# Will this change to a Trainium2 kernel pass its check?

The kernel runs 3 model parts in a row (bitnet, griffin, tinyllama) on the 8 cores of one Trainium2 chip. It is written with Tile and Bass and kept as a source tree under src/, which a build step joins into one file. The check builds it, runs it in the instruction-level simulator with the race detector on, and compares the outputs with a reference. The source before the change passes.

## The change

~~~diff
--- a/src/bitnet/config.py
+++ b/src/bitnet/config.py
@@ -17,7 +17,7 @@
 def model_chunks(chunks, tokens=slice(None)):
     first = [[(2 * r + i, chunks[i][:, r, tokens]) for r in range(8)] for i in (0, 1)]
     return first + [[(16 + a, chunks[2][:, a, tokens]) for a in range(4)]]
-def hidden_chunks(chunks, rest_slot=1):
-    first = [[(8 * i + r, chunks[i][:, r, :]) for r in range(8)] for i in (0, 1, 2)]
-    return first + [[(24 + a, chunks[3][:REST_ROWS, 2 * a + rest_slot, :]) for a in range(4)]]
+def hidden_chunks(chunks):
+    full = [[(8 * i + r, chunks[i][:, r, :]) for r in range(8)] for i in (0, 1, 2)]
+    return [[(24 + a, chunks[3][:REST_ROWS, 2 * a + 1, :]) for a in range(4)]] + full
 
--- a/src/bitnet/ffn.py
+++ b/src/bitnet/ffn.py
@@ -69,8 +69,9 @@
         k.nc.vector.tensor_tensor(y[i][:], outputs[i].view, x1[i][:], op=OP.add)
         done(i, y)
     def halves(n):
-        half, view = k.tile(f"b_hidh{n}"), chunks[n][:]
-        if n == 3:
+        i = (3, 0, 1, 2)[n]
+        half, view = k.tile(f"b_hidh{i}"), chunks[i][:]
+        if i == 3:
             half, view = half[:REST_ROWS], chunks[3][:REST_ROWS, 1:9, :].rearrange("p (a b) t -> p a b t", b=2)[:, :, 0, :]
         take_half(k, half[:], view)
         return [(t, half[:, j, :]) for j, (t, _) in enumerate(hidden_chunks(chunks)[n])]
--- a/src/griffin/branches.py
+++ b/src/griffin/branches.py
@@ -7,9 +7,11 @@
     v.tensor_scalar(acc[0][:], wide[:, 0:T], tap(0), None, op0=OP.mult)
     for j in (1, 2):
         v.scalar_tensor_tensor(acc[j][:], wide[:, j : j + T], tap(j), acc[j - 1][:], op0=OP.mult, op1=OP.add)
-    for out in (mine, acc[3]):
+    def last(out):
         v.scalar_tensor_tensor(out[:], wide[:, 3 : 3 + T], tap(3), acc[2][:], op0=OP.mult, op1=OP.add)
-    return acc[3]
+        return out
+    last(mine)
+    return lambda: last(acc[3])
 def branches(k, ex, gathered, chunks, rstd, wu, wy):
     nc, (first, rest) = k.nc, chunk_sources(chunks)
     outputs = [Output(k.arena.bank("uy")[:, 0:T], w, OWN_COLUMNS[i]) for w in (wu, wy) for i in range(2)]
@@ -28,6 +30,7 @@
         nc.scalar.activation(wide[i][:, 3 : 3 + T], a[:], AF.Identity, bias=k.vectors("griffin_b_u", i))
         own.append(convolve(k, i, wide[i], mine))
         ex.gather(gathered[i][:], mine[:])
+    own = [make() for make in own]
     for i in range(2):
         outputs[2 + i].add(k, rest, True)
         a = k.tile(f"g_side_in{i}")
--- a/src/griffin/layer.py
+++ b/src/griffin/layer.py
@@ -5,7 +5,7 @@
 from src.common.warm import keep_warm
 from src.griffin import branches, ffn, gates
 from src.griffin.config import D
-from src.windows import IN_DOWN2, IN_GATES, IN_OUT2, IN_PROJECT, IN_UP2
+from src.windows import IN_DOWN2, IN_GATES, IN_PROJECT, IN_UP2
 def run(k, y0, handover, prepared, between, outs, send_piece, send_next):
     w, x = k.stream, [y0[i][:, 0:256] for i in range(2)]
     gathered = [k.tile(f"g_u{i}") for i in range(2)]
@@ -22,8 +22,7 @@
     with exchange(k, [*z, *outs]) as ex:
         gates.recurrence(k, ex, z, gathered, w["g_wr"], w["g_wi"], own_u, side, prepared)
         send_piece(ex, 1)
-    w.window(IN_OUT2, z[1][:, 0, :])
-    keep_warm(k, 7.0)
+    keep_warm(k, 8.5)
     handover = HandOver(k, ("g_x1_mine", "g_sq1_", "g_x1g", "g_row1", "g_rows1"), 2)
     with exchange(k, [*handover.outs, *outs]) as ex:
         x1 = ffn.output_projection(k, ex, handover, z, w["g_wo"], x)
--- a/src/windows.py
+++ b/src/windows.py
@@ -1,16 +1,15 @@
 from src.common.base import BF, F32
 START, QUERY = 0, 1
-AFTER_KEYS, AFTER_MIX, IN_UP, IN_DOWN, IN_BRANCHES, IN_GATES, IN_OUT2, IN_UP2, IN_DOWN2, IN_PROJECT = range(2, 12)
+AFTER_KEYS, AFTER_MIX, IN_UP, IN_DOWN, IN_BRANCHES, IN_GATES, IN_UP2, IN_DOWN2, IN_PROJECT = range(2, 11)
 WINDOWS = [
     ["b_wkv"],
     ["b_wq", "b_wo"],
     ["b_wg"],
     ["b_wu"],
-    ["b_wd", "g_wu", "g_wy"],
-    ["g_wo"],
-    ["g_wr", "g_wi"],
-    ["g_wg", "g_wup:1"],
-    ["g_wup:3"],
+    ["b_wd", "g_wu", "g_wy", "g_wo"],
+    ["g_wr"],
+    ["g_wi", "g_wg:2"],
+    ["g_wg:2", "g_wup"],
     ["g_wd", "t_wq"],
     ["t_wk", "t_wv"],
     ["t_kp_raw", "t_vp_raw", "t_wo"],
~~~

## Review

Nothing has been printed yet beyond the change itself, which moves weights between windows, removes IN_OUT2, reorders hidden chunks and delays a convolution. Which files make up src/, and where are the windows and their weights likely to be read?

~~~text
$ wc -l src/*
    1 src/NAME
   37 src/banks.py
   29 src/bitnet/angles.py
   69 src/bitnet/attend.py
   22 src/bitnet/config.py
   63 src/bitnet/embed.py
   79 src/bitnet/ffn.py
   91 src/bitnet/layer.py
   74 src/bitnet/plan.py
   55 src/bitnet/qkv.py
   32 src/bitnet/result.py
   49 src/bitnet/weights.py
   35 src/bitnet/wo.py
  206 src/build.py
   42 src/common/arena.py
   14 src/common/base.py
   32 src/common/consts.py
   41 src/common/exchange.py
   19 src/common/gated.py
   25 src/common/handover.py
   26 src/common/kernel.py
   21 src/common/linear.py
   53 src/common/norms.py
    7 src/common/outputs.py
   10 src/common/rope.py
   30 src/common/section.py
    6 src/common/softmax.py
   59 src/common/stream.py
   16 src/common/transpose.py
   40 src/common/vectors.py
   11 src/common/warm.py
   37 src/griffin/branches.py
   10 src/griffin/config.py
   50 src/griffin/ffn.py
   53 src/griffin/gates.py
   45 src/griffin/layer.py
   47 src/griffin/plan.py
   17 src/griffin/result.py
   11 src/griffin/weights.py
   20 src/inputs.py
    5 src/main.py
   49 src/schedule.py
   15 src/tinyllama/angles.py
   81 src/tinyllama/attend.py
   25 src/tinyllama/cache.py
   13 src/tinyllama/config.py
   16 src/tinyllama/layer.py
   39 src/tinyllama/plan.py
   44 src/tinyllama/qkv.py
   17 src/tinyllama/weights.py
   28 src/tinyllama/wo.py
   18 src/windows.py
 1934 total
~~~

The list showed src/windows.py with 18 lines and src/common/stream.py with 59 lines. How does stream.py turn a window into memory, waits and queues, and what does it do with the suffixes such as ":2"?

~~~text
$ cat -n src/common/stream.py | sed -n '1,59p'
1	from src.common.base import BF, P
2	RING = 40
3	def weight_plan(name, tiles, columns, parts, born, dies):
4	    return [(f"{name}_{i}", [P, n, columns], BF, born, dies) for i, (_, n) in enumerate(cut(tiles, parts))]
5	def landed_plan(windows: dict):
6	    return [(f"landed{n}", [1, 8], dtype, 0, 99) for n, dtype in windows.items()]
7	def cut(tiles, parts):
8	    step = -(-tiles // parts)
9	    return [(first, min(step, tiles - first)) for first in range(0, tiles, step)]
10	class Weight:
11	    def __init__(self, tiles, step):
12	        self.tiles, self.step = tiles, step
13	    def __call__(self, tile, columns=slice(None)):
14	        return self.tiles[tile // self.step][:, tile % self.step, columns]
15	class Stream:
16	    def __init__(self, k, loads, windows):
17	        self.k, self.done, self.count = k, {}, 0
18	        self.sems = [k.tc.alloc_semaphore(f"stream{i}") for i in range(RING)]
19	        self.loads, self.windows = dict(loads), windows
20	        assert set(self.loads) == {n.partition(":")[0] for w in windows for n in w}
21	    def issue(self, tile, pairs, reads=()):
22	        k, sem = self.k, self.sems[self.count % RING]
23	        self.count += 1
24	        with k.tc.tile_critical(name=f"load{self.count}", done={(sem, 16 * len(pairs)): [t[:] for t in (tile, *reads)]}):
25	            for out, in_ in pairs:
26	                k.nc.sync.dma_start(out=out, in_=in_).then_inc(sem, 16)
27	    def load(self, item):
28	        name, _, count = item.partition(":")
29	        makers = self.loads[name](self.k)
30	        weight = self.done.setdefault(name, Weight([], 0))
31	        first = len(weight.tiles)
32	        for i in range(first, first + int(count) if count else len(makers)):
33	            tile = self.k.tile(f"{name}_{i}")
34	            self.issue(tile, makers[i](tile))
35	            weight.tiles.append(tile)
36	            weight.step = weight.tiles[0].shape[1]
37	    def window(self, n, after=None):
38	        if after is not None:
39	            tile = self.k.tile(f"landed{n}")
40	            self.k.nc.sync.dma_start(out=tile[:], in_=after[0:1, 0:8])
41	        for item in self.windows[n]:
42	            self.load(item)
43	    def __getitem__(self, name: str):
44	        return self.done[name]
45	def by_rows(pieces, parts, pattern="(k p) c -> p k c", **sizes):
46	    views = [(at, v.rearrange(pattern, **(sizes or dict(p=P))), v.shape[1]) for at, v in pieces]
47	    def part(first, n):
48	        return lambda tile: [(tile[:, :, at : at + width], v[:, first : first + n, :]) for at, v, width in views]
49	    return [part(first, n) for first, n in cut(views[0][1].shape[1], parts)]
50	def sliced(weight, parts):
51	    return lambda k: by_rows([(0, k.ins[weight][:, :])], parts)
52	def grouped(weight, group, parts):
53	    def load(k):
54	        view = k.ins[weight].rearrange("(r p i) c -> p r (i c)", p=P, i=group)
55	        ranks = view.shape[1]
56	        def part(first, n):
57	            return lambda tile: [(tile[:].rearrange("p (r i) c -> p r (i c)", i=group), view[:, first : first + n])]
58	        return [part(first, n) for first, n in cut(ranks, parts)]
59	    return load
~~~

The list placed the windows in src/windows.py. Which weights does each window hold before the change, and how is a window number mapped to a list entry?

~~~text
$ cat -n src/windows.py | sed -n '1,18p'
1	from src.common.base import BF, F32
2	START, QUERY = 0, 1
3	AFTER_KEYS, AFTER_MIX, IN_UP, IN_DOWN, IN_BRANCHES, IN_GATES, IN_OUT2, IN_UP2, IN_DOWN2, IN_PROJECT = range(2, 12)
4	WINDOWS = [
5	    ["b_wkv"],
6	    ["b_wq", "b_wo"],
7	    ["b_wg"],
8	    ["b_wu"],
9	    ["b_wd", "g_wu", "g_wy"],
10	    ["g_wo"],
11	    ["g_wr", "g_wi"],
12	    ["g_wg", "g_wup:1"],
13	    ["g_wup:3"],
14	    ["g_wd", "t_wq"],
15	    ["t_wk", "t_wv"],
16	    ["t_kp_raw", "t_vp_raw", "t_wo"],
17	]
18	LANDED = {n: BF for n in range(AFTER_KEYS, len(WINDOWS))} | {n: F32 for n in (IN_UP, IN_BRANCHES, IN_UP2)}
~~~

The stream lines showed a ring of 40 semaphores, items with a count suffix, and one small anchor transfer on nc.sync for each window that is called with after; windows.py gave the old window contents. Hazards to weigh: early weights overwriting live bytes, ring reuse, the landed data types. Which births and deaths does the Griffin plan give the moved weights?

~~~text
$ cat -n src/griffin/plan.py | sed -n '1,47p'
1	from src.common.base import BF, F32, P
2	from src.common.norms import rstd_plan
3	from src.common.stream import weight_plan
4	from src.griffin.config import OWN, OWN_HIDDEN, T
5	TWO, FOUR = range(2), range(4)
6	PLAN = [
7	    *weight_plan("g_wu", 16, OWN, 2, 2, 6),
8	    *weight_plan("g_wy", 16, OWN, 2, 2, 6),
9	    *weight_plan("g_wr", 16, OWN, 2, 3, 7),
10	    *weight_plan("g_wi", 16, OWN, 2, 3, 7),
11	    *weight_plan("g_wo", 16, OWN, 2, 3, 8),
12	    *weight_plan("g_wg", 16, OWN_HIDDEN, 4, 4, 9),
13	    *weight_plan("g_wup", 16, OWN_HIDDEN, 4, 5, 9),
14	    *weight_plan("g_wd", 32, OWN, 4, 5, 10),
15	    ("g_rate", [P, 2], F32, 3, 7),
16	    ("g_half_b", [P, 4], F32, 3, 7),
17	    *[(f"g_table{i}", [P, 1], F32, 6, 9) for i in range(2)],
18	    *[(f"g_x_mine{i}", [P, T], BF, 5, 6) for i in TWO],
19	    *[(f"g_sq{i}", [P, T], BF, 5, 6) for i in TWO],
20	    *[(f"g_x{i}", [P, 8, T], BF, 5, 6) for i in TWO],
21	    ("g_row", [1, T], F32, 5, 6),
22	    ("g_rows", [8, T], F32, 5, 6),
23	    *rstd_plan("g_n1", T, 6, 6),
24	    *[(f"g_side_in{i}", [P, T], F32, 6, 6) for i in TWO],
25	    *[(f"g_side{i}", [P, T], F32, 6, 7) for i in TWO],
26	    *[(f"g_u_in{i}", [P, T], F32, 6, 6) for i in TWO],
27	    *[(f"g_wide{i}", [P, T + 3], F32, 6, 6) for i in TWO],
28	    *[(f"g_conv{i}_{j}", [P, T], F32, 6, 7) for i in TWO for j in FOUR],
29	    *[(f"g_u_mine{i}", [P, T], BF, 6, 7) for i in TWO],
30	    *[(f"g_u{i}", [P, 8, T], BF, 6, 7) for i in TWO],
31	    *[(f"g_{n}{i}", [P, T], F32, 7, 7) for i in TWO for n in ("tr", "ti", "keep", "k2", "root", "g1", "feed", "trail")],
32	    *[(f"g_z_mine{i}", [P, T], BF, 7, 8) for i in TWO],
33	    *[(f"g_z{i}", [P, 8, T], BF, 7, 8) for i in TWO],
34	    *[(f"g_x1_{i}", [P, T], F32, 8, 10) for i in TWO],
35	    *[(f"g_x1_mine{i}", [P, T], BF, 8, 9) for i in TWO],
36	    *[(f"g_sq1_{i}", [P, T], BF, 8, 8) for i in TWO],
37	    *[(f"g_x1g{i}", [P, 8, T], BF, 8, 9) for i in TWO],
38	    ("g_row1", [1, T], F32, 8, 9),
39	    ("g_rows1", [8, T], F32, 8, 9),
40	    *rstd_plan("g_n2", T, 9, 9),
41	    *[(f"g_h_{n}{i}", [P, T], F32, 9, 9) for n in "abc" for i in FOUR],
42	    *[(f"g_hid_mine{i}", [P, T], BF, 9, 10) for i in FOUR],
43	    *[(f"g_hid{i}", [P, 8, T], BF, 9, 10) for i in FOUR],
44	    ("g_y", [P, 2, T], BF, 10, 12),
45	    ("g_y_mine", [P, 2, OWN], BF, 11, 12),
46	    ("g_y_all", [P, 8, 2, OWN], BF, 11, 13),
47	]
~~~

The Griffin plan was asked for its births and deaths. How does src/common/arena.py place a planned tile in SBUF, and does it check overlap by birth and death?

~~~text
$ cat -n src/common/arena.py | sed -n '1,42p'
1	from src.common.base import BF, F32, P, size_of
2	LIMIT = 207 * 1024
3	BANK_BYTES = 2048
4	class Entry:
5	    def __init__(self, name, shape, dtype, born, dies):
6	        self.name, self.shape, self.dtype, self.born, self.dies = name, list(shape), dtype, born, dies
7	        size = size_of(dtype)
8	        for n in shape[1:]:
9	            size *= n
10	        self.size = -(-size // 32) * 32
11	        self.offset = None
12	def place(entries: list[Entry], limit: int = LIMIT) -> int:
13	    top, done = 0, []
14	    for e in sorted(entries, key=lambda e: (-e.size, e.born, e.name)):
15	        spot = 0
16	        for other in sorted((o for o in done if o.born <= e.dies and e.born <= o.dies), key=lambda o: o.offset):
17	            if other.offset - spot >= e.size:
18	                break
19	            spot = max(spot, other.offset + other.size)
20	        e.offset = spot
21	        done.append(e)
22	        top = max(top, spot + e.size)
23	    assert top <= limit, f"SBUF plan needs {top} bytes a partition, {limit} are there"
24	    return top
25	class Arena:
26	    def __init__(self, sbuf, psum, entries: list[tuple], banks: dict[str, tuple]):
27	        self.sbuf, self.psum, self.banks, self.uses = sbuf, psum, banks, {}
28	        self.entries = {e[0]: Entry(*e) for e in entries}
29	        assert len(self.entries) == len(entries), "two entries of one name"
30	        self.top = place(list(self.entries.values()))
31	    def tile(self, name: str):
32	        e = self.entries.pop(name)
33	        return self.sbuf.tile(e.shape, e.dtype, name=name, tag=name, offset=e.offset)
34	    def bank(self, name: str, dtype=F32):
35	        n = self.uses[name] = self.uses.get(name, -1) + 1
36	        bank = self.banks[name][n % len(self.banks[name])]
37	        shape = [P, BANK_BYTES // size_of(dtype)]
38	        return self.psum.tile(shape, dtype, name=f"{name}_{n}", tag=f"{name}_{bank}", offset=bank * BANK_BYTES)
39	    def half(self, name: str):
40	        return self.bank(name, BF)
41	def usage(entries) -> list[int]:
42	    return [sum(e.size for e in entries if e.born <= s <= e.dies) for s in range(14)]
~~~

The plan lines showed births for the moved weights at steps 3 to 5, and the place function keeps apart tiles whose steps meet. How does src/bitnet/ffn.py use hidden_chunks, halves and the hidden tiles?

~~~text
$ cat -n src/bitnet/ffn.py | sed -n '1,79p'
1	from src.bitnet.config import OWN_HIDDEN, REST, REST_AT, REST_ROWS, T, hidden_chunks, model_chunks
2	from src.bitnet.embed import take_half
3	from src.bitnet.wo import own_outputs, project_own
4	from src.common.base import AF, OP, P
5	from src.common.gated import Job, run
6	from src.common.linear import Output
7	from src.common.stream import Weight
8	def rest_weights(k, wg, wu):
9	    tiles = [k.tile(f"b_wr_{i}") for i in range(5)]
10	    for tile, gate, lift in zip(tiles, wg.tiles, wu.tiles):
11	        k.nc.gpsimd.memset(tile[:, :, REST:REST_AT], 0.0)
12	        for at, source in ((0, gate), (REST_AT, lift)):
13	            k.nc.gpsimd.tensor_copy(tile[:, :, at : at + REST], source[:, :, OWN_HIDDEN - REST :])
14	    return Weight(tiles, 4)
15	def clear_rests(k, gathered):
16	    k.nc.vector.memset(gathered[3][32:REST_AT], 0.0)
17	def activate(r3):
18	    def steps(s, job, ready):
19	        nc, (a, b, c, mine) = s.k.nc, job.tiles
20	        n = job.rows
21	        s.wait(nc.scalar, *ready)
22	        relu = s.signal(nc.scalar.activation(a[:n], job.gate_view, AF.Relu), "act")
23	        s.wait(nc.scalar, relu)
24	        square = s.signal(nc.scalar.activation(b[:n], a[:n], AF.Square), "act")
25	        s.wait(nc.vector, *ready)
26	        scaled = s.signal(nc.vector.tensor_tensor(c[:n], job.lift_view, r3[:n], op=OP.mult), "dve")
27	        s.wait(nc.vector, square, scaled)
28	        return s.signal(nc.vector.tensor_tensor(mine[:n], b[:n], c[:n], op=OP.mult), "dve")
29	    return steps
30	def make_job(k, i, gate, lift, sources, banks, views=None, rows=P):
31	    tiles = [k.tile(name) for name in (*(f"b_h_{n}{i}" for n in "abc"), f"b_hid_mine{i}")]
32	    job = Job(gate, lift, sources, tiles, banks)
33	    job.gate_view, job.lift_view = views or (gate.view, lift.view)
34	    job.rows = rows
35	    return job
36	def up(k, ex, gathered, chunks, rstd, wg, wu, wr):
37	    nc, sources = k.nc, model_chunks(chunks)
38	    def pair(i):
39	        banks = [k.arena.bank("gu") for _ in range(2)]
40	        return banks, [Output(bank[:, 0:T], w, slice(i, 3 * P, 3)) for bank, w in zip(banks, (wg, wu))]
41	    bank = k.arena.bank("rest")
42	    last = Output(bank[:REST_ROWS, 0:T], wr, slice(0, REST_ROWS))
43	    banks0, first = pair(0)
44	    for out in (last, *first):
45	        out.add(k, sources[0], False)
46	    left = sources[1] + sources[2]
47	    rstd.totals()
48	    for out in (last, *first):
49	        out.add(k, left, True)
50	    r3, lift = rstd.spread(), k.tile("b_h_d3")
51	    nc.scalar.copy(lift[:REST], last.view[REST_AT:REST_ROWS])
52	    jobs = [
53	        make_job(k, 3, last, None, None, [bank], (last.view[0:REST], lift[:REST]), REST),
54	        make_job(k, 0, *first, None, banks0),
55	    ]
56	    for i in (1, 2):
57	        banks, outputs = pair(i)
58	        jobs.append(make_job(k, i, *outputs, sources[0] + left, banks))
59	    run(k, "b_up", jobs, activate(r3), [*wg.tiles, *wu.tiles, *chunks, r3, lift])
60	    mine = jobs[0].tiles[3][:REST]
61	    ex.gather(gathered[3][0:REST, 1:9, :], mine)
62	    ex.gather(gathered[3][REST_AT:REST_ROWS, 0:8, :], mine)
63	    for i in range(3):
64	        ex.gather(gathered[i][:], jobs[1 + i].tiles[3][:])
65	def down(k, chunks, weights, x1, done):
66	    y = []
67	    def finish(i):
68	        y.append(k.tile(f"b_y{i}"))
69	        k.nc.vector.tensor_tensor(y[i][:], outputs[i].view, x1[i][:], op=OP.add)
70	        done(i, y)
71	    def halves(n):
72	        half, view = k.tile(f"b_hidh{n}"), chunks[n][:]
73	        if n == 3:
74	            half, view = half[:REST_ROWS], chunks[3][:REST_ROWS, 1:9, :].rearrange("p (a b) t -> p a b t", b=2)[:, :, 0, :]
75	        take_half(k, half[:], view)
76	        return [(t, half[:, j, :]) for j, (t, _) in enumerate(hidden_chunks(chunks)[n])]
77	    outputs = own_outputs(k, weights, "down")
78	    project_own(k, outputs, hidden_chunks(chunks), halves, 3, finish)
79	    return y
~~~

BitNet's feed-forward file was asked for its hidden tiles. Which lines of src/ call window, issue, hidden_chunks, rest_slot, take_half, or name IN_OUT2 and landed tiles?

~~~text
$ grep -rnE '\.window\(|\.issue\(|hidden_chunks|rest_slot|take_half|IN_OUT2|landed|LANDED|convolve|b_hidh' src
src/griffin/layer.py:8:from src.windows import IN_DOWN2, IN_GATES, IN_OUT2, IN_PROJECT, IN_UP2
src/griffin/layer.py:18:    w.window(IN_GATES, gathered[1][:, 0, :])
src/griffin/layer.py:25:    w.window(IN_OUT2, z[1][:, 0, :])
src/griffin/layer.py:32:    w.window(IN_UP2, handover.rows)
src/griffin/layer.py:38:    w.window(IN_DOWN2, hidden[3][:, 0, :])
src/griffin/layer.py:44:    w.window(IN_PROJECT, gathered[:, 0, 0, :])
src/griffin/branches.py:4:def convolve(k, i, wide, mine):
src/griffin/branches.py:29:        own.append(convolve(k, i, wide[i], mine))
src/windows.py:3:AFTER_KEYS, AFTER_MIX, IN_UP, IN_DOWN, IN_BRANCHES, IN_GATES, IN_OUT2, IN_UP2, IN_DOWN2, IN_PROJECT = range(2, 12)
src/windows.py:18:LANDED = {n: BF for n in range(AFTER_KEYS, len(WINDOWS))} | {n: F32 for n in (IN_UP, IN_BRANCHES, IN_UP2)}
src/schedule.py:10:from src.common.stream import Stream, landed_plan
src/schedule.py:21:from src.windows import LANDED, WINDOWS
src/schedule.py:22:PLAN = [*consts.PLAN, *warm.PLAN, *landed_plan(LANDED), *vectors.plan(VECTOR_ROWS), *BITNET, *GRIFFIN, *TINYLLAMA]
src/common/stream.py:5:def landed_plan(windows: dict):
src/common/stream.py:6:    return [(f"landed{n}", [1, 8], dtype, 0, 99) for n, dtype in windows.items()]
src/common/stream.py:34:            self.issue(tile, makers[i](tile))
src/common/stream.py:39:            tile = self.k.tile(f"landed{n}")
src/common/vectors.py:19:        k.stream.issue(self.rows, pairs)
src/common/vectors.py:21:        k.stream.issue(self.short, [(self.short[:], view)])
src/tinyllama/angles.py:6:    k.stream.issue(row, [(row[:, i, at : at + 32], k.ins[name][:, :]) for i, name in enumerate(names) for at in (0, 32)])
src/tinyllama/layer.py:7:    x = qkv.take_half(k, gathered)
src/tinyllama/attend.py:73:    k.stream.issue(v_row, [(v_row[:].rearrange("o b e -> o (b e)"), v[:])], [v])
src/tinyllama/qkv.py:11:def take_half(k, gathered):
src/bitnet/config.py:20:def hidden_chunks(chunks, rest_slot=1):
src/bitnet/config.py:22:    return first + [[(24 + a, chunks[3][:REST_ROWS, 2 * a + rest_slot, :]) for a in range(4)]]
src/bitnet/layer.py:17:    k.stream.window(START)
src/bitnet/layer.py:19:    k.stream.window(QUERY)
src/bitnet/layer.py:41:    embed.take_half(k, half[:], hT)
src/bitnet/layer.py:65:    w.window(IN_DOWN, hidden[2][:, 0, :])
src/bitnet/layer.py:74:    w.window(IN_BRANCHES, handover.rows)
src/bitnet/layer.py:79:    k.stream.window(AFTER_KEYS, raw[:, 0, :])
src/bitnet/layer.py:84:    k.stream.window(AFTER_MIX, chunks[2][:, 0, :])
src/bitnet/layer.py:90:    k.stream.window(IN_UP, handover.rows)
src/bitnet/plan.py:67:    *[(f"b_hidh{i}", [P, 8, HALF], BF, 5, 5) for i in THREE],
src/bitnet/plan.py:68:    ("b_hidh3", [P, 4, HALF], BF, 5, 5),
src/bitnet/ffn.py:1:from src.bitnet.config import OWN_HIDDEN, REST, REST_AT, REST_ROWS, T, hidden_chunks, model_chunks
src/bitnet/ffn.py:2:from src.bitnet.embed import take_half
src/bitnet/ffn.py:72:        half, view = k.tile(f"b_hidh{n}"), chunks[n][:]
src/bitnet/ffn.py:75:        take_half(k, half[:], view)
src/bitnet/ffn.py:76:        return [(t, half[:, j, :]) for j, (t, _) in enumerate(hidden_chunks(chunks)[n])]
(47 lines in all)
~~~

The lines of ffn.py showed that chunk 3 is gathered first, in two parts, and that project_own receives hidden_chunks, halves and the number 3. How does src/bitnet/wo.py use that number, the halves and the start and stop marks?

~~~text
$ cat -n src/bitnet/wo.py | sed -n '1,35p'
1	from src.bitnet.config import HALF, T, TWO, model_chunks
2	from src.bitnet.embed import take_half
3	from src.common.base import OP, P
4	from src.common.linear import Output
5	COLUMNS = (slice(0, TWO, 2), slice(1, TWO, 2), slice(TWO, TWO + P))
6	def own_outputs(k, weights, name):
7	    return [Output(k.arena.bank(name)[:, 0:width], weights, c) for c, width in zip(COLUMNS, (T, T, HALF))]
8	def project_own(k, outputs, chunks, halves, early, done):
9	    half = []
10	    for n in range(early):
11	        for out in outputs[:2]:
12	            out.add(k, chunks[n], False)
13	        half.append(halves(n))
14	        outputs[2].add(k, half[n], False)
15	    half += [halves(n) for n in range(early, len(chunks))]
16	    rest = [s for c in chunks[early:] for s in c]
17	    for i in (0, 1):
18	        outputs[i].add(k, rest, True)
19	        done(i)
20	    outputs[2].add(k, [s for h in half[early:] for s in h], True)
21	    done(2)
22	def output_projection(k, ex, handover, chunks, weights, xT):
23	    x1 = []
24	    def done(i):
25	        x1.append(k.tile(f"b_x1_{i}"))
26	        k.nc.vector.tensor_tensor(x1[i][:], outputs[i].view, xT[i][:], op=OP.add)
27	        handover.send(ex, i, x1[i][:], k.vectors("bitnet_g_m3") if i == 2 else k.vectors("bitnet_g_m", i), k.consts.ones[:])
28	    def halves(n):
29	        half = k.tile(f"b_mixh{n}")
30	        take_half(k, half[:], chunks[n])
31	        return [(tile, half[:, j, :]) for j, (tile, _) in enumerate(model_chunks(chunks)[n])]
32	    outputs = own_outputs(k, weights, "wo")
33	    project_own(k, outputs, model_chunks(chunks), halves, 2, done)
34	    handover.send_squares(ex)
35	    return x1
~~~

The project_own call was to be followed into wo.py. How does src/common/linear.py set the start and stop marks and pick weight rows when a chunk of fewer rows comes first?

~~~text
$ cat -n src/common/linear.py | sed -n '1,21p'
1	class Output:
2	    def __init__(self, view, weights, columns, fresh=True):
3	        self.view, self.weights, self.columns, self.started = view, weights, columns, not fresh
4	        self.shared = view.shape[-1] * 2 <= 512
5	    def add(self, k, sources, last):
6	        for n, (tile, moving) in enumerate(sources):
7	            stop = last and n == len(sources) - 1
8	            weights = self.weights(tile, self.columns)[: moving.shape[0]]
9	            inst = k.nc.tensor.matmul(self.view, weights, moving, start=not self.started, stop=stop, skip_group_check=self.shared)
10	            self.started = True
11	        return inst
12	def project(k, view, weights, columns, sources):
13	    Output(view, weights, columns).add(k, sources, True)
14	def waves(k, outputs, chunks, early, done):
15	    for sources in chunks[:early]:
16	        for out in outputs:
17	            out.add(k, sources, False)
18	    rest = [s for sources in chunks[early:] for s in sources]
19	    for i, out in enumerate(outputs):
20	        out.add(k, rest, True)
21	        done(i)
~~~

In wo.py the first three chunks go one by one to outputs 0 and 1 and halves, the fourth closes with stop; linear.py cuts the weights to the rows of the moving side. What tiles does src/common/vectors.py plan and issue, and how many loads of the ring?

~~~text
$ cat -n src/common/vectors.py | sed -n '1,40p'
1	from src.common.base import BF, F32, P
2	from src.common.transpose import transpose
3	def plan(rows: int) -> list[tuple]:
4	    return [
5	        ("vector_rows", [P, 2 * P], BF, 0, 3),
6	        ("vector_single", [1, P], BF, 0, 3),
7	        ("vectors", [P, 2, rows], F32, 3, 99),
8	    ]
9	class Vectors:
10	    def __init__(self, k, sources: list, single):
11	        self.at, at, pairs = {}, 0, []
12	        self.rows = k.tile("vector_rows")
13	        for names, view in sources:
14	            pairs.append((self.rows[at : at + len(names), :], view))
15	            self.at.update({name: at + n for n, name in enumerate(names)})
16	            at += len(names)
17	        name, view = single
18	        self.at[name] = at
19	        k.stream.issue(self.rows, pairs)
20	        self.short = k.tile("vector_single")
21	        k.stream.issue(self.short, [(self.short[:], view)])
22	        self.count = at + 1
23	    def turn(self, k):
24	        self.columns = k.tile("vectors")
25	        assert self.columns.shape[2] == self.count, self.count
26	        bank = k.arena.half("vec")
27	        ps, single = bank[:, 0:64].rearrange("p (i n) -> p i n", i=2), bank[:, 64:65]
28	        n = self.count - 1
29	        for i in range(2):
30	            transpose(k, ps[:, i, 0:n], self.rows[0:n, i::2])
31	        transpose(k, single, self.short[:])
32	        k.nc.vector.tensor_copy(self.columns[:, :, 0:n], ps[:, :, 0:n])
33	        k.nc.vector.tensor_copy(self.columns[:, 0, n : n + 1], single)
34	    def __call__(self, name: str, i: int = 0):
35	        at = self.at[name]
36	        return self.columns[:, i, at : at + 1]
37	    def both(self, name: str):
38	        return self.columns[:, :, self.at[name]]
39	def row_of(view):
40	    return view.rearrange("(o c) -> o c", o=1)
~~~

The vectors file was asked for its plan and issues. At lines 76 to 91 of src/bitnet/layer.py, what runs before and after the window IN_UP?

~~~text
$ cat -n src/bitnet/layer.py | sed -n '76,91p'
76	def run(k, after_keys, meanwhile):
77	    x, gain, table, mask = load(k)
78	    hT, rstd, raw = keys_and_values(k, x, gain)
79	    k.stream.window(AFTER_KEYS, raw[:, 0, :])
80	    own = embed.load_own_input(k)
81	    after_keys()
82	    queries, tables = query_heads(k, hT, rstd, table, mask)
83	    chunks = attention(k, queries, tables, raw)
84	    k.stream.window(AFTER_MIX, chunks[2][:, 0, :])
85	    xT = embed.turn_own_input(k, *own)
86	    k.vectors.turn(k)
87	    handover = HandOver(k, ("b_x1_mine", "b_sq", "b_x1g", "b_row", "b_rows"), 3)
88	    with exchange(k, handover.outs) as ex:
89	        x1 = wo.output_projection(k, ex, handover, chunks, k.stream["b_wo"], xT)
90	    k.stream.window(IN_UP, handover.rows)
91	    return feed_forward(k, x1, handover, meanwhile)
~~~

vector_rows dies at step 3 and is turned before IN_UP. Still open: ring reuse. In src/bitnet/weights.py, how many loads do the BitNet weights make, as a part of what sets the ring positions of the later loads?

~~~text
$ cat -n src/bitnet/weights.py | sed -n '1,49p'
1	from src.bitnet.config import OWN_HIDDEN, REST, REST_AT, SHARED, TILES, TWO
2	from src.common.base import P
3	from src.common.stream import by_rows
4	def keys_values(k):
5	    def pairs(tile):
6	        names = ("bitnet_w_k", "bitnet_w_v")
7	        return [(tile[:, s], k.ins[n].rearrange("(p k) c -> p k c", k=TILES)) for s, n in enumerate(names)]
8	    return [pairs]
9	def own_columns(k, w):
10	    return [(0, w[:, k.rank.own(TWO)]), (TWO, w[:, k.rank.shared(P, SHARED)])]
11	def model_columns(weight, parts, **how):
12	    return lambda k: by_rows(own_columns(k, k.ins[weight]), parts, **how)
13	def model_rows(weight, parts):
14	    def load(k):
15	        w = k.ins[weight]
16	        main = w[0:SHARED, :].rearrange("(r p i) c -> p r (i c)", p=P, i=2)
17	        rest = w[SHARED:, :].rearrange("(a p) c -> p a c", p=P)
18	        def part(first, n):
19	            return lambda tile: [(tile[:].rearrange("p (r i) c -> p r (i c)", i=2), main[:, first : first + n])]
20	        step = 8 // parts
21	        return [part(r, step) for r in range(0, 8, step)] + [lambda tile: [(tile[:], rest)]]
22	    return load
23	def hidden_rows(weight):
24	    def load(k):
25	        columns = own_columns(k, k.ins[weight])
26	        def full(i):
27	            def pairs(tile):
28	                for at, w in columns:
29	                    rows = w.rearrange("(r q) c -> r q c", q=OWN_HIDDEN)[:, 0 : 3 * P, :]
30	                    yield tile[:, :, at : at + w.shape[1]], rows.rearrange("r (p i) c -> i p r c", i=3)[i]
31	            return lambda tile: list(pairs(tile))
32	        def rest(tile):
33	            k.nc.gpsimd.memset(tile[32:REST_AT], 0.0)
34	            out = []
35	            for b in range(2):
36	                for at, w in columns:
37	                    rows = w.rearrange("(a b q) c -> b q a c", b=2, q=OWN_HIDDEN)[b, 3 * P :]
38	                    out.append((tile[b * REST_AT : b * REST_AT + REST, :, at : at + w.shape[1]], rows))
39	            return out
40	        return [full(i) for i in range(3)] + [rest]
41	    return load
42	LOADS = [
43	    ("b_wkv", keys_values),
44	    ("b_wq", model_columns("bitnet_w_q", 4, pattern="(p k) c -> p k c", k=TILES)),
45	    ("b_wo", model_columns("bitnet_w_o", 4)),
46	    ("b_wg", model_rows("bitnet_w_gate", 4)),
47	    ("b_wu", model_rows("bitnet_w_up", 4)),
48	    ("b_wd", hidden_rows("bitnet_w_down")),
49	]
~~~

weights.py gives parts of 1, 4, 4, 5, 5 and 4 for BitNet. The entry rule for a ring member still in flight was not shown. Does the changed kernel pass the check?

## Verdict

1. Change: g_wo moves from IN_DOWN to IN_UP, g_wr to IN_DOWN, half of g_wg to IN_BRANCHES, the rest of g_wup to IN_GATES; IN_OUT2 disappears; the hidden rest is consumed first; acc[3] is computed later.
2. Bytes: place() keeps tiles with meeting steps apart. g_wo, g_wr and g_wi are born at 3, g_wg at 4, g_wup at 5. IN_UP follows the wo exchange of step 3; vector_rows (dies 3) is turned before it. Closed for the plan lines read.
3. Windows: the list has 11 entries, the constants follow, and the F32 entries of LANDED are picked through those constants. load() continues at len(weight.tiles), so g_wg:2 twice gives four tiles.
4. Ring: load order is unchanged, so each load keeps its semaphore. The entry rule was not read, so this stays open at small weight.
5. Down: hidden_chunks and halves agree on index, b_hidh name and REST_ROWS; Output sets start by first use. Chunk 3 is gathered first.
6. Convolution: g_wide lasts through 6, g_conv through 7; each closure has its own acc and wide, and own is rebuilt.
7. The largest risk is step 4, which likely holds: passes.

Forecast: passes.

## The check

~~~text
tile_stack_bitnet_griffin_tinyllama.py: 50 modules, 1781 lines
Relative error of output 0 in the simulator: 5.557e-03
Relative error of output 1 in the simulator: 7.027e-03
Relative error of output 2 in the simulator: 7.036e-03
1 passed
~~~

## What the pass rests on

The run passed with three relative errors below 1e-2, yet it does not name the guard that mattered. The plan births of the moved weights are one candidate. What do the docs say about a tile placed by offset over a tile that is still in use, and about its release?

~~~text
$ grep -rnE 'offset=|overlap.*tile|released? (tile|slot)|after (its|the) release|use[sd]? after' docs/trainium-docs/programming-models/02-tile.md
(library or docs, not printed)
~~~

The docs were asked about release over an offset. Which values do T, HALF, OWN and OWN_HIDDEN take in src/bitnet/config.py, so that sizes of the tiles beside g_wo follow?

~~~text
$ cat -n src/bitnet/config.py | sed -n '1,23p'
1	from src.common.base import token_tiles
2	T = 320
3	HALF = 160
4	D = 2560
5	TILES = 20
6	KV_HEADS = 5
7	KV_SHARE = 80
8	SCALE = 0.088388348
9	TOKENS = token_tiles(T)
10	HALF_TOKENS = token_tiles(HALF)
11	OWN = 384
12	OWN_HIDDEN = 432
13	REST = 48
14	REST_AT = 64
15	REST_ROWS = REST_AT + REST
16	TWO, SHARED = 256, 2048
17	def model_chunks(chunks, tokens=slice(None)):
18	    first = [[(2 * r + i, chunks[i][:, r, tokens]) for r in range(8)] for i in (0, 1)]
19	    return first + [[(16 + a, chunks[2][:, a, tokens]) for a in range(4)]]
20	def hidden_chunks(chunks):
21	    full = [[(8 * i + r, chunks[i][:, r, :]) for r in range(8)] for i in (0, 1, 2)]
22	    return [[(24 + a, chunks[3][:REST_ROWS, 2 * a + 1, :]) for a in range(4)]] + full
~~~

The BitNet sizes were asked for. Which values do OWN, OWN_HIDDEN and T take in src/griffin/config.py, for the bytes of g_wo, g_wg and g_wup?

~~~text
$ cat -n src/griffin/config.py | sed -n '1,10p'
1	from src.common.base import token_tiles
2	T = 256
3	D = 2048
4	OWN = 256
5	OWN_HIDDEN = 512
6	TOKENS = token_tiles(T)
7	OWN_COLUMNS = [slice(i, OWN, 2) for i in range(2)]
8	HIDDEN_COLUMNS = [slice(i, OWN_HIDDEN, 4) for i in range(4)]
9	def chunk_sources(chunks):
10	    return [[(len(chunks) * r + i, chunk[:, r, :]) for r in range(8)] for i, chunk in enumerate(chunks)]
~~~

The config lines give T 320, OWN 384 and OWN_HIDDEN 432 for BitNet, 256 and 512 for Griffin. The Tile page, line 48, says of tiles placed with offset= that a first write waits until earlier tiles on those bytes are used for the last time. In lib/concourse/tile_rust.pyi, manual_schedule is declared at line 667. Does it keep traced order, so that a wait for a later use cannot resolve?

~~~text
$ cat -n lib/concourse/tile_rust.pyi | sed -n '667,700p'
(library or docs, not printed)
~~~

The manual_schedule lines were asked about traced order. The docs grep pointed to the Tile offsets section of the Tile page, from line 46. What does it say of a tile placed over another whose uses are traced later?

~~~text
$ cat -n docs/trainium-docs/programming-models/02-tile.md | sed -n '46,68p'
(library or docs, not printed)
~~~

The Tile page shows that a first write to shared bytes waits for the last use of tiles written there earlier; the manual_schedule stub did not say whether traced order is kept. IN_UP at step 4 now loads g_wo, so its birth of 3 in src/griffin/plan.py is the choice to test. What happens when it is born at 5?

The birth of g_wo at step 3 keeps it off tiles that live through step 4, such as b_wg and b_wu. The old window IN_DOWN would likely have been served by a birth at 5; the new window IN_UP loads g_wo before feed_forward is traced. Born at 5, g_wo likely falls on b_wg bytes, whose last use in ffn.up comes after the load. The first write of g_wo then waits for a use traced later, so if that use, or work it needs, is held behind the load by the order kept, the scheduler should find no instruction to start.

~~~diff
--- a/src/griffin/plan.py
+++ b/src/griffin/plan.py
@@ -8,7 +8,7 @@
     *weight_plan("g_wy", 16, OWN, 2, 2, 6),
     *weight_plan("g_wr", 16, OWN, 2, 3, 7),
     *weight_plan("g_wi", 16, OWN, 2, 3, 7),
-    *weight_plan("g_wo", 16, OWN, 2, 3, 8),
+    *weight_plan("g_wo", 16, OWN, 2, 5, 8),
     *weight_plan("g_wg", 16, OWN_HIDDEN, 4, 4, 9),
     *weight_plan("g_wup", 16, OWN_HIDDEN, 4, 5, 9),
     *weight_plan("g_wd", 32, OWN, 4, 5, 10),
~~~

Deadlock at the build: Tile's scheduler likely stops at the load of g_wo in IN_UP, which waits for bytes still held by tiles of step 4, likely b_wg, so the 8 cores never run.

~~~text
tile_stack_bitnet_griffin_tinyllama.py: 50 modules, 1781 lines
E   concourse.bass_interp.DeadlockException: Deadlock detected!
E   Tile g_wo_0_955 (needed by I-6933, InstRemoteWaitInc from src/common/stream.py:24) is waiting for a slot of tag 'g_wo_0' (without tag= or offset=, a tile's tag is its name) of pool 'sbuf' (bufs=1); live tiles on the bytes of that tag's free slots: b_wg_2_396, b_wg_3_401.
E   If tiles on the same bytes must be live at the same time, give one of them other bytes, for example with offset= or a larger ring window.
Core 0 deadlocked waiting for tile slot g_wo_0_955 (space=SB, bytes=524288, tag=Some("g_wo_0_sbuf_95")) in I-6933
(cores stuck: [0]; every core's waits and its program are in check.log)
1 failed
~~~

## Why

In src/griffin/plan.py both g_wo tiles are born at step 3, and place() in src/common/arena.py keeps tiles whose steps meet on separate bytes. The changed IN_UP loads g_wo before feed_forward is traced. With the birth at 5 as the sole edit to the passing version, the build stopped in Tile's scheduler: the load of g_wo_0 waited for bytes on which b_wg_2 and b_wg_3 were still live. That edit also lets place() move other tiles. The runs do not isolate the semaphore ring, the other moved weights, the hidden-chunk order or the deferred convolution. In these runs g_wo born at step 3 held, loaded at IN_DOWN before the change and at IN_UP after it, while g_wo born at step 5 and loaded at IN_UP failed on bytes where b_wg was live.

Read before the verdict: src/common/stream.py:1-59, src/windows.py:1-18, src/griffin/plan.py:1-47, src/common/arena.py:1-42, src/bitnet/ffn.py:1-79, src/bitnet/wo.py:1-35, src/common/linear.py:1-21, src/common/vectors.py:1-40, src/bitnet/layer.py:76-91, src/bitnet/weights.py:1-49.
